# Will this change to a Trainium2 kernel pass its check?

The kernel runs 3 model parts in a row (ast, sdxl, stablelm) on the 8 cores of one Trainium2 chip. It is written with Tile and Bass and kept as a source tree under src/, which a build step joins into one file. The check builds it, runs it in the instruction-level simulator with the race detector on, and compares the outputs with a reference. The source before the change passes.

## The change

~~~diff
--- a/src/ast/layer.py
+++ b/src/ast/layer.py
@@ -4,7 +4,7 @@
 from src.common.attend import attend
 from src.common.consts import clear_qk, zero_row
 from src.common.dims import CORES, OWN
-def run(k, p, fillers, sdxl):
+def run(k, p, fillers, constants, sdxl):
     nc = k.nc
     clear_qk(k, p.Q, p.K, p.V)
     loaded = k.loaded("x", nc.vector)
@@ -15,7 +15,7 @@
         x = p.x_in if i == 0 else p.x
         qkv(k, p, i, x, [(x[:, a:z], tally, mark) for a, z, tally, mark in pieces], fillers.pop(0))
         p.ones = zero_row(k, p.Q)
-        attend(k, p, HEADS, window=26)
+        attend(k, p, HEADS, window=30, filler=constants if i == 0 else None)
         if i == 1:
             sdxl.load_wide(k, ("b_o",))
         pieces = out(k, p, i)
--- a/src/ast/plan.py
+++ b/src/ast/plan.py
@@ -7,7 +7,7 @@
 COLUMN_KEYS = ("g_a", "b_a", "b_q", "b_k", "g_m", "b_m", "b_up")
 WIDE_KEYS = ("b_v", "b_o", "b_down")
 def columns(k):
-    parts = [((key, i), k.ins[f"ast_{key}"][i, :]) for i in range(LAYERS) for key in COLUMN_KEYS]
+    parts = [(key, k.ins[f"ast_{key}"].rearrange("l n -> (l n)")) for key in COLUMN_KEYS]
     return Columns(k, "ast", KEPT + KEPT_PLAN["cols"][0], parts, SHARED + SHARED_PLAN["scratch"][0])
 def weights(k):
     out = []
--- a/src/common/arena.py
+++ b/src/common/arena.py
@@ -18,15 +18,15 @@
     recs=(27520, 64),
     onehot=(27584, 1024),
     nmc=(28608, 64),
-    nmcT=(28672, 576),
-    kvc=(29248, 832),
-    lm_tables=(30080, 512),
-    lm_cos=(30592, 672),
-    lm_sin=(31264, 672),
-    lm_masks=(31936, 512),
-    idle=(32448, 1024),
+    nmcT=(28672, 1152),
+    kvc=(29824, 832),
+    lm_tables=(30656, 512),
+    lm_cos=(31168, 672),
+    lm_sin=(31840, 672),
+    lm_masks=(32512, 512),
+    idle=(33024, 1024),
 )
-KEPT_BYTES = 33472
+KEPT_BYTES = 34048
 SHARED = KEPT + KEPT_BYTES
 SHARED_PLAN = dict(
     qT=(0, 1920),
@@ -45,7 +45,8 @@
     Vc=(35840, 3840),
     mem=(62208, 4096),
     memT=(51968, 4096),
-    PTc=(23296, 3840),
+    q2=(21760, 3840),
+    PTc=(39680, 3840),
     mix_tok=(27904, 2560),
     hT_all=(6400, 15360),
     sdxl_part=(21760, 15360),
--- a/src/common/attend.py
+++ b/src/common/attend.py
@@ -1,16 +1,18 @@
 from src.common.dims import ACTF, ALU, AXIS, BF16, HEAD, P, SCALE, UNIT
 from src.common.heads import mix_plan
 V_COLS = HEAD + 2
-def attend(k, p, heads, window):
+def attend(k, p, heads, window, filler=None):
     ex, nc = k.exchange, k.nc
     att = Attention(k, heads, p)
     k.stream.window(window, p.got["v"])
     def after_unit(u):
         k.dve.wait(nc.gpsimd, k.dve.at)
         ex.send("mix", mix_plan(heads, u, p.mixT, p.mix_in))
-    ready_qk = p.got["k"] + [p.got["q"], (k.pool, p.ones), (k.act, k.act.at)]
+    ready_qk = [p.got["k"], p.got["q"], (k.pool, p.ones), (k.act, k.act.at)]
     ex.sent("mix").wait(nc.vector, ex.sent("mix").at)
-    k.warm(14, k.arena.banks[7])
+    if filler:
+        filler()
+    k.warm(10, k.arena.banks[7])
     att.run(ready_qk, [p.got["v"]], after_unit)
     p.got["mix"] = ex.got("mix", 8 * heads.slots)
     nc.scalar.preload_act_table(ACTF.Gelu_apprx_tanh)
@@ -30,11 +32,12 @@
             tally.wait(nc.tensor, mark)
         last = len(self.h.units) - 1
         steps = [(u, tb, half) for u in range(last + 1) for tb in range(3) for half in range(2)]
-        def scores(n):
+        def scores(n, warm=0):
             for s in steps[:n]:
                 self.score(*s)
+                self.k.warm(warm, self.a_bank)
             del steps[:n]
-        scores(8)
+        scores(8, warm=1)
         self.row(0)
         lag = None
         for u in range(last + 1):
--- a/src/common/consts.py
+++ b/src/common/consts.py
@@ -12,9 +12,10 @@
 class Columns:
     def __init__(self, k, name, offset, parts, rows_at):
         self.k, self.name, self.parts, self.first = k, f"{name}_cols", parts, {}
-        total = 0
+        total, self.layer_cols = 0, {}
         for key, src in parts:
             self.first[key] = total
+            self.layer_cols[key] = src.shape[-1] // P // 2
             total += src.shape[-1] // P
         assert total <= P
         self.total = total
@@ -37,7 +38,8 @@
         for eng in (nc.vector, nc.scalar):
             k.dve.wait(eng, m)
     def get(self, key, start=0, n=1):
-        at = self.first[key] + start
+        key, layer = key if isinstance(key, tuple) else (key, 0)
+        at = self.first[key] + layer * self.layer_cols[key] + start
         return self.cols[:, at : at + n]
 def clear_qk(k, Q, K, V):
     nc = k.nc
--- a/src/common/core.py
+++ b/src/common/core.py
@@ -21,6 +21,8 @@
         self.idle_mark = self.dve.at
     def warm(self, n, bank):
         nc = self.nc
+        if not n:
+            return
         self.dve.wait(nc.tensor, self.idle_mark)
         bank.claim(nc.tensor)
         for _ in range(n):
--- a/src/common/qkv.py
+++ b/src/common/qkv.py
@@ -10,10 +10,6 @@
     for name, out, mine in (("k", p.kT, banks[0:2]), ("q", p.qT, banks[2:4])):
         channel_blocks(k, s, name, out, mine)
         plan = k_plan(s.heads, p.kT, p.K) if name == "k" else q_plan(s.heads, p.qT, p.Q)
-        if name == "k":
-            k.exchange.send(name, plan, ends=lambda d: f"k{d}")
-            p.got[name] = [k.exchange.got(f"k{d}", 1) for d in range(8)]
-            continue
         k.exchange.send(name, plan)
         p.got[name] = k.exchange.got(name, 8)
     for n, (entry, col, at, cols) in enumerate(s.pieces):
--- a/src/schedule.py
+++ b/src/schedule.py
@@ -25,7 +25,9 @@
     with section(k, "ast"):
         k.stream.add(stream_order(k, a, s, q))
         a.cols.load()
-        k.stream.window(31)
+        k.stream.window(2)
+        k.loaded("ast_cols", nc.sync)
+        k.stream.window(30)
         s.cols.load()
         q.cols.load()
         q.load_angles(k)
@@ -39,17 +41,18 @@
             memory.values(k, s)
         def warm():
             k.warm(8, k.arena.banks[5])
-        pieces = ast.run(k, a, [warm, warm, lambda: memory.turn(k, s), keys_values], s)
+        def constants():
+            s.cols.turn(k.arena.banks[5])
+            lm_plan.constants(k, q, *k.arena.banks[4:6])
+        pieces = ast.run(k, a, [warm, warm, lambda: memory.turn(k, s), keys_values], constants, s)
         ast.gather(k, a, y0_all)
         memory.send(k, s)
         s.load_wide(k, ("b_co", "b_down"))
     with section(k, "sdxl_attention", apart=(y0_all,)):
-        s.cols.turn(k.arena.banks[5])
         pieces = sdxl.attention(k, s, a.y0, pieces, a.x_mark)
         hand_over(k, y0_all, "y0", ranks=(0,))
     store(tc, outs[0], y0_all)
     with section(k, "sdxl"):
-        lm_plan.constants(k, q, *k.arena.banks[4:6])
         pieces = sdxl.rest(k, s, pieces)
     with section(k, "lm_heads", apart=(y1_all,)):
         lm.heads(k, q, pieces)
--- a/src/sdxl/cross_attention.py
+++ b/src/sdxl/cross_attention.py
@@ -1,93 +1,96 @@
 from src.common.dims import ACTF, ALU, AXIS, BF16, HEAD, OWN, P, SCALE
 from src.common.norm import layer_norm
-from src.common.qkv import Split, channel_blocks
+from src.common.proj import block_T
 from src.common.residual import project
-from src.sdxl.config import CHUNKS, EPS, HEADS, MEM, PIECES, WIDTH
-PARTS = ((0, 4), (4, 4), (8, 2))
-def sides(n):
-    return ((0, slice(0, HEAD), slice(0, n)), (1, slice(HEAD, P), slice(4, 4 + n)))
+from src.sdxl.config import CHUNKS, EPS, MEM, PIECES
+GROUPS = ((0, 4), (4, 4), (8, 2))
+V_COLS = HEAD + 1
 def queries(k, p, pieces):
-    cols = p.cols
+    nc, cols = k.nc, p.cols
     sources = [(p.x[:, a:z], tally, mark) for a, z, tally, mark in pieces]
     g, b = (lambda c: cols.get("g_c", c)), (lambda c: cols.get("b_c", c))
-    for tally, mark in layer_norm(k, p.x, sources, EPS, CHUNKS, g, b, k.arena.banks[6:8], on_act=3, filler=lambda: k.warm(8, k.arena.banks[5])):
-        tally.wait(k.nc.tensor, mark)
-    split = Split("sdxl", HEADS, CHUNKS, blocks=(("0", 5), ("1", 5)), pieces=PIECES)
-    k.exchange.sent("q").wait(k.nc.vector, k.exchange.sent("q").at)
-    channel_blocks(k, split, "cq", p.qT, k.arena.banks[0:2])
+    warm = lambda: k.warm(8, k.arena.banks[5])
+    for tally, mark in layer_norm(k, p.x, sources, EPS, CHUNKS, g, b, k.arena.banks[6:8], on_act=3, filler=warm):
+        tally.wait(nc.tensor, mark)
+    for half, bank in enumerate(k.arena.banks[0:2]):
+        w = k.stream.use(f"sdxl_cq{half}")
+        bank.claim(nc.tensor)
+        for j in range(5):
+            ins = block_T(k, bank.ap[:, j * OWN : (j + 1) * OWN], w, j * P, k.norm.hT, CHUNKS)
+        m = k.pe.tick(ins)
+        k.stream.release(f"sdxl_cq{half}", m)
+        k.pe.wait(nc.vector, m)
+        src = bank.ap[:, : 5 * OWN].rearrange("p (j n) -> p j n", j=5)
+        for side, rows in enumerate((slice(0, HEAD), slice(HEAD, P))):
+            k.dve.tick(nc.vector.tensor_copy(p.q2[rows, 5 * half : 5 * half + 5, side, :], src[rows]))
+        bank.give(k.dve)
     k.norm.hT_free = [(k.pe, k.pe.at)]
+    k.dve.wait(nc.tensor, k.dve.at)
 def scores(k, p, n):
     nc = k.nc
-    first, count = PARTS[n]
-    for side, rows, cols in sides(count):
-        bank = k.arena.banks[2 * (n % 2) + side]
-        bank.claim(nc.tensor)
-        for j in range(count):
-            out = bank.ap[:OWN, j * MEM : (j + 1) * MEM]
-            ins = nc.tensor.matmul(out, lhsT=p.qT[rows, first + j, :], rhs=p.KTc[rows, first + j, :], start=True, stop=True)
-        k.pe.wait(nc.vector, k.pe.tick(ins))
-        src = bank.ap[:OWN, : count * MEM].rearrange("t (j m) -> t j m", j=count)
-        k.dve.tick(nc.vector.tensor_reduce(p.nmc[:, n, cols], src, axis=AXIS.X, op=ALU.max, negate=True))
-        bank.give(k.dve)
+    bank = k.arena.banks[n % 2]
+    bank.claim(nc.tensor)
+    for j in range(4):
+        pair, side = 2 * n + j // 2, j % 2
+        ins = nc.tensor.matmul(bank.ap[:OWN, j * MEM : (j + 1) * MEM], lhsT=p.q2[:, pair, side, :], rhs=p.KTc[:, pair, :], start=True, stop=True)
+    k.pe.wait(nc.vector, k.pe.tick(ins))
+    src = bank.ap[:OWN].rearrange("t (j m) -> t j m", j=4)
+    k.dve.tick(nc.vector.tensor_reduce(p.nmc[:, 4 * n : 4 * n + 4], src, axis=AXIS.X, op=ALU.max, negate=True))
+    bank.give(k.dve)
     return k.dve.at
-def maxima(k, p, n, mark):
-    nc = k.nc
-    bank = k.arena.banks[7]
+def maxima(k, p, g, mark):
+    nc, bank = k.nc, k.arena.banks[7]
+    first, count = GROUPS[g]
     k.dve.wait(nc.tensor, mark)
     bank.claim(nc.tensor)
-    count = PARTS[n][1]
-    for _, rows, cols in sides(count):
-        out = bank.ap.bitcast(BF16)[rows.start : rows.start + count, :OWN]
-        ins = nc.tensor.transpose(out, p.nmc[:, n, cols], k.ident[:OWN, :OWN])
+    out = bank.ap.bitcast(BF16)[:count, : 2 * OWN]
+    for side in range(2):
+        src = p.nmc[:, 2 * first + side : 2 * (first + count) : 2]
+        ins = nc.tensor.transpose(out[:, side * OWN : (side + 1) * OWN], src, k.ident[:OWN, :OWN])
     k.pe.wait(nc.scalar, k.pe.tick(ins))
-    for _, rows, _ in sides(count):
-        part = slice(rows.start, rows.start + count)
-        k.act.tick(nc.scalar.copy(p.nmcT[part, n, :], bank.ap.bitcast(BF16)[part, :OWN]))
+    k.act.tick(nc.scalar.copy(p.nmcT[:count, g, :], out))
     bank.give(k.act)
     return k.act.at
-def probs(k, p, n, mark):
+def probs(k, p, g, mark):
     nc = k.nc
-    first, count = PARTS[n]
+    first, count = GROUPS[g]
     k.act.wait(nc.tensor, mark)
-    for side, rows, _ in sides(count):
-        bank = k.arena.banks[4 + side]
+    marks = []
+    for half in range(count // 2):
+        bank = k.arena.banks[2 + half]
         bank.claim(nc.tensor)
-        pick = slice(rows.start, rows.start + count)
-        for j in range(count):
-            out = bank.ap[:, j * OWN : (j + 1) * OWN]
-            nc.tensor.matmul(out, lhsT=p.KTc[rows, first + j, :], rhs=p.qT[rows, first + j, :], start=True, stop=False)
-            ins = nc.tensor.matmul(out, lhsT=p.onehot[pick, j, :], rhs=p.nmcT[pick, n, :], start=False, stop=True)
+        for j in range(2):
+            pair = first + 2 * half + j
+            out = bank.ap[:, j * 2 * OWN : (j + 1) * 2 * OWN]
+            nc.tensor.matmul(out, lhsT=p.KTc[:, pair, :], rhs=p.q2[:, pair].rearrange("p s n -> p (s n)"), start=True, stop=False)
+            ins = nc.tensor.matmul(out, lhsT=p.onehot[:, pair - first, :], rhs=p.nmcT[:, g, :], start=False, stop=True)
         k.pe.wait(nc.scalar, k.pe.tick(ins))
-        dst = p.PTc[:, 2 * first + side * count : 2 * first + (side + 1) * count, :]
-        src = bank.ap[:, : count * OWN].rearrange("r (j t) -> r j t", j=count)
-        k.act.tick(nc.scalar.activation(dst, src, ACTF.Exp, scale=SCALE))
+        dst = p.PTc[:, 2 * first + 4 * half : 2 * first + 4 * half + 4, :].rearrange("p h n -> p (h n)")
+        marks.append(k.act.tick(nc.scalar.activation(dst, bank.ap[:, : 4 * OWN], ACTF.Exp, scale=SCALE)))
         bank.give(k.act)
-    return k.act.at
-def values(k, p, n, mark):
+    return marks
+def values(k, p, g, marks):
     nc = k.nc
-    first, count = PARTS[n]
-    k.act.wait(nc.tensor, mark)
-    width = HEAD + 1
-    for side, _, _ in sides(count):
-        bank = k.arena.banks[2 * (n % 2) + side]
+    first, count = GROUPS[g]
+    for half in range(count // 2):
+        bank = k.arena.banks[4 + half]
+        k.act.wait(nc.tensor, marks[half])
         bank.claim(nc.tensor)
-        for j in range(count):
-            probs = p.PTc[:, 2 * first + side * count + j, :]
-            v = p.Vc[:, 2 * (first + j) + side, :width]
-            ins = nc.tensor.matmul(bank.ap[:OWN, j * width : (j + 1) * width], lhsT=probs, rhs=v, start=True, stop=True)
+        heads = slice(2 * first + 4 * half, 2 * first + 4 * half + 4)
+        for j in range(4):
+            h = heads.start + j
+            ins = nc.tensor.matmul(bank.ap[:OWN, j * V_COLS : (j + 1) * V_COLS], lhsT=p.PTc[:, h, :], rhs=p.Vc[:, h, :V_COLS], start=True, stop=True)
         k.pe.wait(nc.vector, k.pe.tick(ins))
-        src = bank.ap[:OWN, : count * width].rearrange("t (j e) -> t j e", j=count)
-        heads = slice(2 * first + side, 2 * (first + count), 2)
+        src = bank.ap[:OWN, : 4 * V_COLS].rearrange("t (j e) -> t j e", j=4)
         rec = p.rec[:, heads]
         k.dve.wait(nc.vector, k.dve.tick(nc.vector.reciprocal(rec, src[:, :, HEAD])))
-        wide = rec.unsqueeze(2).to_broadcast([OWN, count, HEAD])
+        wide = rec.unsqueeze(2).to_broadcast([OWN, 4, HEAD])
         k.dve.tick(nc.vector.tensor_tensor(p.mix_tok[:, heads, :], src[:, :, :HEAD], wide, op=ALU.mult))
         bank.give(k.dve)
     return k.dve.at
-def turn(k, p, n, mark):
-    nc = k.nc
-    first, count = PARTS[n]
-    bank = k.arena.banks[6]
+def turn(k, p, g, mark):
+    nc, bank = k.nc, k.arena.banks[6]
+    first, count = GROUPS[g]
     k.dve.wait(nc.tensor, mark)
     bank.claim(nc.tensor)
     out = bank.ap.bitcast(BF16)
@@ -100,27 +103,28 @@
     bank.give(k.act)
 def cross(k, p, pieces):
     nc = k.nc
+    k.pool.wait(nc.tensor, k.pool.at)
     queries(k, p, pieces)
-    k.loaded("sdxl_b_co", nc.vector)
-    xb_mark = k.dve.tick(nc.vector.tensor_tensor(p.xb[:], p.x[:], p.wide_of("b_co"), op=ALU.add))
-    k.dve.wait(nc.tensor, k.dve.at)
     tally, mark = p.got["memory"]
     tally.wait(nc.tensor, mark)
     k.exchange.sent("mix").wait(nc.vector, k.exchange.sent("mix").at)
     k.pe.wait(nc.scalar, k.pe.at)
-    marks = [scores(k, p, 0), scores(k, p, 1)]
-    rows = [maxima(k, p, 0, marks[0])]
+    marks = [scores(k, p, n) for n in range(4)]
+    rows = [maxima(k, p, 0, marks[1])]
+    marks.append(scores(k, p, 4))
     done = [probs(k, p, 0, rows[0])]
-    rows.append(maxima(k, p, 1, marks[1]))
-    marks.append(scores(k, p, 2))
+    rows.append(maxima(k, p, 1, marks[3]))
+    rows.append(maxima(k, p, 2, marks[4]))
     done.append(probs(k, p, 1, rows[1]))
-    rows.append(maxima(k, p, 2, marks[2]))
     m = values(k, p, 0, done[0])
     done.append(probs(k, p, 2, rows[2]))
     turn(k, p, 0, m)
     m = values(k, p, 1, done[1])
     turn(k, p, 1, m)
-    turn(k, p, 2, values(k, p, 2, done[2]))
+    m = values(k, p, 2, done[2])
+    k.loaded("sdxl_b_co", nc.vector)
+    xb_mark = k.dve.tick(nc.vector.tensor_tensor(p.xb[:], p.x[:], p.wide_of("b_co"), op=ALU.add))
+    turn(k, p, 2, m)
     k.act.wait(nc.tensor, k.act.at)
     return project(k, p, "sdxl_co", p.mix_in, CHUNKS, PIECES, k.arena.banks[0:4], xb_mark)
 
--- a/src/sdxl/layer.py
+++ b/src/sdxl/layer.py
@@ -1,6 +1,7 @@
 from src.common.attend import attend
 from src.common.consts import zero_row
 from src.common.dims import CORES, OWN
+from src.sdxl import memory
 from src.sdxl.config import HEADS
 from src.sdxl.cross_attention import cross
 from src.sdxl.mlp import mlp
@@ -10,6 +11,7 @@
     qkv(k, p, y0, pieces)
     p.ones = zero_row(k, p.Q)
     attend(k, p, HEADS, window=60)
+    memory.clear_q2(k, p)
     return out(k, p, y0)
 def rest(k, p, pieces):
     return mlp(k, p, cross(k, p, pieces))
--- a/src/sdxl/memory.py
+++ b/src/sdxl/memory.py
@@ -2,12 +2,18 @@
 from src.sdxl.config import CHUNKS, MEM, MEM_CHUNKS, OWN_KV
 def constants(k, p):
     nc = k.nc
-    k.pool.wait(nc.gpsimd, k.pool.at)
-    k.pool.tick(nc.gpsimd.memset(p.Vc[:, :, HEAD], 1.0))
-    for r in (0, HEAD):
-        src = k.ident[r : r + 4, r : r + 4].unsqueeze(2).to_broadcast([4, 4, P])
+    def pool(emit):
         k.pool.wait(nc.gpsimd, k.pool.at)
-        k.pool.tick(nc.gpsimd.tensor_copy(p.onehot[r : r + 4], src))
+        k.pool.tick(emit())
+    pool(lambda: nc.gpsimd.memset(p.Vc[:, :, HEAD], 1.0))
+    pool(lambda: nc.gpsimd.memset(p.nmcT[:], 0.0))
+    pool(lambda: nc.gpsimd.tensor_copy(p.onehot[:], k.ident[:, 0:4].unsqueeze(2).to_broadcast([P, 4, P])))
+def clear_q2(k, p):
+    nc = k.nc
+    k.pe.wait(nc.gpsimd, k.pe.at)
+    for side, rows in ((0, slice(HEAD, P)), (1, slice(0, HEAD))):
+        k.pool.wait(nc.gpsimd, k.pool.at)
+        k.pool.tick(nc.gpsimd.memset(p.q2[rows, :, side, :], 0.0))
 def turn(k, p):
     nc, banks, sums = k.nc, k.arena.banks, k.exchange.sent("sums")
     k.loaded("mem", nc.tensor)
--- a/src/sdxl/plan.py
+++ b/src/sdxl/plan.py
@@ -40,8 +40,9 @@
         self.KTc = a.shared("KTc", [P, CHUNKS, MEM], BF16)
         self.Vc = a.shared("Vc", [MEM, 2 * CHUNKS, HEAD + 2], BF16)
         self.onehot = a.kept("onehot", [P, 4, P], BF16)
-        self.nmc = a.kept("nmc", [OWN, 3, 8], BF16)
-        self.nmcT = a.kept("nmcT", [P, 3, OWN], BF16)
+        self.q2 = a.shared("q2", [P, CHUNKS, 2, OWN], BF16)
+        self.nmc = a.kept("nmc", [OWN, 2 * CHUNKS], BF16)
+        self.nmcT = a.kept("nmcT", [P, 3, 2 * OWN], BF16)
         self.PTc = a.shared("PTc", [P, 2 * CHUNKS, OWN], BF16)
         self.mix_tok = a.shared("mix_tok", [OWN, 2 * CHUNKS, HEAD], BF16)
         self.rec = a.kept("stats", [OWN, 2 * CHUNKS], F32, tag="sdxl_rec")
~~~

## Review

The change moves PTc, adds q2 to the shared plan, merges the k receive counts, and moves constants earlier. The memory plan is in src/common/arena.py. Which byte ranges do q2, PTc, nmcT and the other names take?

~~~text
$ cat -n src/common/arena.py | sed -n '1,80p'
1	from src.common.dims import BANK, BF16, F32, P
2	from src.common.tally import Slot
3	RING = 91 * 1024
4	KEPT = RING
5	KEPT_PLAN = dict(
6	    ident=(0, 256),
7	    cols=(256, 1024),
8	    wide=(1280, 9216),
9	    x=(10496, 5120),
10	    xb=(15616, 5120),
11	    xn=(20736, 2560),
12	    hT=(23296, 1920),
13	    mix_in=(25216, 1920),
14	    stats=(27136, 192),
15	    small=(27328, 64),
16	    nm2=(27392, 64),
17	    nmb=(27456, 64),
18	    recs=(27520, 64),
19	    onehot=(27584, 1024),
20	    nmc=(28608, 64),
21	    nmcT=(28672, 576),
22	    kvc=(29248, 832),
23	    lm_tables=(30080, 512),
24	    lm_cos=(30592, 672),
25	    lm_sin=(31264, 672),
26	    lm_masks=(31936, 512),
27	    idle=(32448, 1024),
28	)
29	KEPT_BYTES = 33472
30	SHARED = KEPT + KEPT_BYTES
31	SHARED_PLAN = dict(
32	    qT=(0, 1920),
33	    kT=(1920, 1920),
34	    v=(3840, 2560),
35	    Q=(6400, 3840),
36	    K=(10240, 4608),
37	    V=(14848, 3840),
38	    PT0=(18688, 4608),
39	    PT1=(23296, 4608),
40	    mixT=(27904, 2304),
41	    mixn0=(30208, 384),
42	    mixn1=(30592, 384),
43	    scratch=(30976, 2304),
44	    KTc=(33280, 2560),
45	    Vc=(35840, 3840),
46	    mem=(62208, 4096),
47	    memT=(51968, 4096),
48	    PTc=(23296, 3840),
49	    mix_tok=(27904, 2560),
50	    hT_all=(6400, 15360),
51	    sdxl_part=(21760, 15360),
52	    ast_hT=(39680, 2304),
53	    ast_hid=(41984, 4608),
54	    ast_part=(46592, 1536),
55	    ast_sums=(48128, 1536),
56	    sums_in=(39680, 17920),
57	    hid=(57600, 7680),
58	    act0=(65280, 768),
59	    act1=(66048, 768),
60	    lm_hT=(0, 10752),
61	    lm_xres=(10752, 1536),
62	    lm_mix_all=(12288, 10240),
63	    lm_q=(22528, 1344),
64	    lm_k=(23872, 1344),
65	    lm_t0=(25216, 1344),
66	    lm_t1=(26560, 1344),
67	    lm_spun0=(27904, 1344),
68	    lm_spun1=(29248, 1344),
69	    lm_Q=(30592, 2688),
70	    lm_K=(33280, 2688),
71	    lm_PT0=(35968, 1920),
72	    lm_PT1=(37888, 1920),
73	    lm_V=(39808, 1600),
74	    lm_mix=(41408, 1536),
75	    lm_mixT=(42944, 1280),
76	    lm_vT=(44224, 1344),
77	    lm_x_odd=(45568, 2560),
78	    lm_y=(48128, 1536),
79	    lm_rows=(49664, 12288),
80	)
~~~

The plan puts q2 at 21760 with 3840 bytes, inside the ranges of PT0 and PT1, and PTc at 39680 with 3840 bytes, inside sums_in and over ast_hT and the start of ast_hid. Hazards: q2 against PT0, PT1 and sdxl_part; PTc against sums_in. The change alters src/common/attend.py around the ready list, the warm-ups and the score steps. What does src/common/attend.py do with banks and the ready list?

~~~text
$ cat -n src/common/attend.py | sed -n '1,80p'
1	from src.common.dims import ACTF, ALU, AXIS, BF16, HEAD, P, SCALE, UNIT
2	from src.common.heads import mix_plan
3	V_COLS = HEAD + 2
4	def attend(k, p, heads, window):
5	    ex, nc = k.exchange, k.nc
6	    att = Attention(k, heads, p)
7	    k.stream.window(window, p.got["v"])
8	    def after_unit(u):
9	        k.dve.wait(nc.gpsimd, k.dve.at)
10	        ex.send("mix", mix_plan(heads, u, p.mixT, p.mix_in))
11	    ready_qk = p.got["k"] + [p.got["q"], (k.pool, p.ones), (k.act, k.act.at)]
12	    ex.sent("mix").wait(nc.vector, ex.sent("mix").at)
13	    k.warm(14, k.arena.banks[7])
14	    att.run(ready_qk, [p.got["v"]], after_unit)
15	    p.got["mix"] = ex.got("mix", 8 * heads.slots)
16	    nc.scalar.preload_act_table(ACTF.Gelu_apprx_tanh)
17	    k.warm(8, k.arena.banks[5])
18	class Attention:
19	    def __init__(self, k, heads, p):
20	        self.k, self.h = k, heads
21	        self.Q, self.K, self.V, self.mixT, self.PT, self.mixn = p.Q, p.K, p.V, p.mixT, p.PT, p.mixn
22	        b = k.arena.banks
23	        self.s_banks, self.t_banks, self.a_bank, self.r_bank = b[0:2], [b[2:4], b[4:6]], b[6], b[7]
24	        self.nm2, self.nmb, self.recs = p.maxima
25	        self.row_marks, self.t_marks, self.norm_marks = {}, {}, {}
26	    def run(self, ready_qk, ready_v, after_unit):
27	        nc = self.k.nc
28	        self.ready_v, self.after_unit = ready_v, after_unit
29	        for tally, mark in ready_qk:
30	            tally.wait(nc.tensor, mark)
31	        last = len(self.h.units) - 1
32	        steps = [(u, tb, half) for u in range(last + 1) for tb in range(3) for half in range(2)]
33	        def scores(n):
34	            for s in steps[:n]:
35	                self.score(*s)
36	            del steps[:n]
37	        scores(8)
38	        self.row(0)
39	        lag = None
40	        for u in range(last + 1):
41	            for j in range(3):
42	                self.probs(u, j)
43	                if lag is not None:
44	                    self.values(*lag)
45	                lag = (u, j)
46	                if j == 1 and u > 0:
47	                    self.turn(u - 1)
48	                if j == 1 and u < last:
49	                    self.row(u + 1)
50	                scores(4 if (u, j) == (0, 0) else 2)
51	        self.values(*lag)
52	        self.turn(last)
53	    def score(self, u, tb, half):
54	        k, nc = self.k, self.k.nc
55	        slot, q0, _ = self.h.units[u]
56	        bank = self.s_banks[half]
57	        bank.claim(nc.tensor)
58	        q = self.Q[:, q0 + tb * P : q0 + (tb + 1) * P]
59	        m = k.pe.tick(nc.tensor.matmul(bank.ap[:, :UNIT], lhsT=q, rhs=self.K[:, slot, half * UNIT : (half + 1) * UNIT], start=True, stop=True))
60	        k.pe.wait(nc.vector, m)
61	        k.dve.tick(nc.vector.tensor_reduce(self.nm2[:, u % 2, tb, half : half + 1], bank.ap[:, :UNIT], axis=AXIS.X, op=ALU.max, negate=True))
62	        bank.give(k.dve)
63	        if (tb, half) == (2, 1):
64	            k.dve.wait(nc.vector, k.dve.at)
65	            if u >= 2:
66	                k.pe.wait(nc.vector, self.row_marks[u - 2][0])
67	            nm = self.nm2[:, u % 2]
68	            k.dve.tick(nc.vector.tensor_tensor(self.nmb[:, u % 2, 0:3], nm[:, :, 0], nm[:, :, 1], op=ALU.min))
69	            self.row_marks[u] = [None, k.dve.at]
70	    def row(self, u):
71	        k, nc = self.k, self.k.nc
72	        _, q0, _ = self.h.units[u]
73	        k.dve.wait(nc.tensor, self.row_marks[u][1])
74	        self.r_bank.claim(nc.tensor)
75	        out = self.r_bank.ap[HEAD : HEAD + 1]
76	        for tb in range(3):
77	            ins = nc.tensor.matmul(out[:, tb * P : (tb + 1) * P], lhsT=self.nmb[:, u % 2, tb : tb + 1], rhs=k.ident[:], start=True, stop=True)
78	        m = self.row_marks[u][0] = k.pe.tick(ins)
79	        k.pe.wait(nc.scalar, m)
80	        self.row_marks[u][1] = k.act.tick(nc.scalar.copy(self.Q[HEAD : HEAD + 1, q0 : q0 + UNIT], out[:, :UNIT]))
~~~

The second part of attend.py holds the rest of the Attention class. Which engines write and read PT0 and PT1 at the end of attention, and which banks are used?

~~~text
$ cat -n src/common/attend.py | sed -n '80,148p'
80	        self.row_marks[u][1] = k.act.tick(nc.scalar.copy(self.Q[HEAD : HEAD + 1, q0 : q0 + UNIT], out[:, :UNIT]))
81	        self.r_bank.give(k.act)
82	    def probs(self, u, j):
83	        k, nc = self.k, self.k.nc
84	        slot, q0, _ = self.h.units[u]
85	        if j == 0:
86	            k.act.wait(nc.tensor, self.row_marks[u][1])
87	        pair = self.t_banks[(3 * u + j) % 2]
88	        for i, bank in enumerate(pair):
89	            bank.claim(nc.tensor)
90	            keys = self.K[:, slot, (2 * j + i) * P : (2 * j + i + 1) * P]
91	            ins = nc.tensor.matmul(bank.ap[:, :UNIT], lhsT=keys, rhs=self.Q[:, q0 : q0 + UNIT], start=True, stop=True)
92	        k.pe.wait(nc.scalar, k.pe.tick(ins))
93	        first = 2 + 2 * ((3 * u + j) % 2)
94	        src = k.arena.psum[:, first : first + 2, :UNIT]
95	        pt = self.PT[u % 2]
96	        if j == 0:
97	            pt.claim(nc.scalar)
98	        self.t_marks[u, j] = k.act.tick(nc.scalar.activation(pt.ap[:, 2 * j : 2 * j + 2, :], src, ACTF.Exp, scale=SCALE))
99	        for bank in pair:
100	            bank.give(k.act)
101	    def values(self, u, j):
102	        k, nc = self.k, self.k.nc
103	        slot, _, _ = self.h.units[u]
104	        if (u, j) == (0, 0):
105	            for tally, mark in self.ready_v:
106	                tally.wait(nc.tensor, mark)
107	        if j == 0:
108	            self.a_bank.claim(nc.tensor)
109	        k.act.wait(nc.tensor, self.t_marks[u, j])
110	        pt, n = self.PT[u % 2], HEAD + 1
111	        for c in (2 * j, 2 * j + 1):
112	            v = self.V[:, c, V_COLS * slot : V_COLS * slot + n]
113	            for tb in range(3):
114	                ins = nc.tensor.matmul(
115	                    self.a_bank.ap[:, tb * n : (tb + 1) * n],
116	                    lhsT=pt.ap[:, c, tb * P : (tb + 1) * P],
117	                    rhs=v,
118	                    start=(c, tb) == (0, 0),
119	                    stop=c == 5,
120	                    skip_group_check=True,
121	                )
122	        if j < 2:
123	            return
124	        k.pe.wait(nc.vector, k.pe.tick(ins))
125	        pt.give(k.pe)
126	        sums = self.a_bank.ap[:, : 3 * n].rearrange("t (b n) -> t b n", b=3)
127	        rec = self.recs[:, u % 2, 0:3]
128	        k.dve.wait(nc.vector, k.dve.tick(nc.vector.reciprocal(rec, sums[:, :, HEAD])))
129	        mixn = self.mixn[u % 2]
130	        mixn.claim(nc.vector)
131	        k.dve.tick(nc.vector.tensor_tensor(mixn.ap, sums[:, :, :HEAD], rec.unsqueeze(2).to_broadcast([P, 3, HEAD]), op=ALU.mult))
132	        self.a_bank.give(k.dve)
133	        self.norm_marks[u] = k.dve.at
134	    def turn(self, u):
135	        k, nc = self.k, self.k.nc
136	        slot, q0, _ = self.h.units[u]
137	        rows = self.h.mix_rows(slot)
138	        k.dve.wait(nc.tensor, self.norm_marks[u])
139	        self.r_bank.claim(nc.tensor)
140	        out, mixn = self.r_bank.ap.bitcast(BF16)[rows], self.mixn[u % 2]
141	        for tb in range(3):
142	            ins = nc.tensor.transpose(out[:, tb * P : (tb + 1) * P], mixn.ap[:, tb, :], k.ident[:])
143	        k.pe.wait(nc.vector, k.pe.tick(ins))
144	        mixn.give(k.pe)
145	        at = self.h.mix_col(slot) + (q0 - 2 * slot * UNIT)
146	        k.dve.tick(nc.vector.tensor_copy(self.mixT[rows, at : at + UNIT], out[:, :UNIT]))
147	        self.r_bank.give(k.dve)
148	        self.after_unit(u)
~~~

The arena lines give named offsets with no lifetime check in what was read, and Slot comes from tally.py; attention lets ACT write PT and PE read it, on banks 0 to 7. What do Slot.claim and Slot.give wait for, in particular a claim after a claim without a give, as the new warm on a_bank makes?

~~~text
$ cat -n src/common/tally.py | sed -n '1,26p'
1	class Tally:
2	    def __init__(self, tc, name):
3	        self.sem = tc.alloc_semaphore(name)
4	        self.at = 0
5	        self.seen = {}
6	    def tick(self, ins, by=1):
7	        ins.then_inc(self.sem, by)
8	        self.at += by
9	        return self.at
10	    def expect(self, by):
11	        self.at += by
12	        return self.at
13	    def wait(self, eng, mark):
14	        if mark > self.seen.get(eng.engine, 0):
15	            eng.wait_ge(self.sem, mark)
16	            self.seen[eng.engine] = mark
17	class Slot:
18	    def __init__(self, ap):
19	        self.ap = ap
20	        self.credits = []
21	    def claim(self, eng):
22	        for tally, mark in self.credits:
23	            tally.wait(eng, mark)
24	        self.credits = []
25	    def give(self, tally, mark=None):
26	        self.credits.append((tally, tally.at if mark is None else mark))
~~~

The attend lines take p.got["k"] as a list of eight pairs before the change, and one pair after it. How does src/common/exchange.py build semaphores with ends, and which increments can a count of 8 on one semaphore receive?

~~~text
$ cat -n src/common/exchange.py | sed -n '1,60p'
1	from concourse import bass
2	from src.common.chip import ARMS, ENGINES, FAR, NEAR, place_of, rank_of
3	from src.common.dims import CORES
4	from src.common.tally import Tally
5	PORTS = 32
6	class Exchange:
7	    def __init__(self, k):
8	        self.k, self.nc = k, k.nc
9	        self.arrivals, self.departures = {}, {}
10	    def arrived(self, name):
11	        if name not in self.arrivals:
12	            self.arrivals[name] = Tally(self.k.tc, f"arrived_{name}")
13	        return self.arrivals[name]
14	    def sent(self, name):
15	        if name not in self.departures:
16	            self.departures[name] = Tally(self.k.tc, f"sent_{name}")
17	        return self.departures[name]
18	    def send(self, name, plan, distances=range(CORES), ends=None):
19	        ends = ends or (lambda d: name)
20	        for d in distances:
21	            self.arrived(ends(d))
22	        counts, idle = set(), []
23	        for arm in self.nc.gpsimd.switch_core_id(n=ARMS):
24	            me = rank_of(arm)
25	            transfers = []
26	            for mask, group in ((NEAR, range(0, 4)), (FAR, range(4, 8))):
27	                pieces = []
28	                for d in group:
29	                    if d not in distances:
30	                        continue
31	                    moves = plan(me, me ^ d)
32	                    end = dict(write_sem=self.arrived(ends(d)).sem, **place_of(arm, me ^ d))
33	                    moves = [m for src, dst in moves for m in cut(src, dst)]
34	                    if mask == FAR:
35	                        moves = moves[len(moves) // 2 :] + moves[: len(moves) // 2]
36	                    pieces += [([src], [bass.Dst(dst, **end)]) for src, dst in moves]
37	                if pieces:
38	                    transfers.append(bass.RemoteDMATransfer(dma_engine_mask=mask, pieces=pieces))
39	            if transfers:
40	                self.nc.gpsimd.remote_dma_fused(transfers, local_sem=self.sent(name).sem)
41	                counts.add(ENGINES * len(transfers))
42	            else:
43	                idle.append(rank_of(arm))
44	        assert len(counts) == 1, (name, counts)
45	        if idle:
46	            for arm in self.nc.gpsimd.switch_core_id(n=ARMS):
47	                if rank_of(arm) in idle:
48	                    self.nc.gpsimd.sem_inc(self.sent(name).sem, max(counts))
49	        self.sent(name).expect(counts.pop())
50	    def got(self, name, senders):
51	        return self.arrived(name), self.arrived(name).expect(ENGINES * senders)
52	    def drain(self, *names):
53	        for name, tally in self.departures.items():
54	            if not names or name in names:
55	                tally.wait(self.nc.gpsimd, tally.at)
56	def cut(src, dst):
57	    side = dst if "SB" in str(dst.space) else src
58	    first, n = side.start_partition(), side.shape[0]
59	    edges = [0] + [e for e in range(1, n) if (first + e) % PORTS == 0] + [n]
60	    return [(src[a:z], dst[a:z]) for a, z in zip(edges, edges[1:])]
~~~

Which offsets do the sdxl columns, their rows and rec get in src/sdxl/plan.py?

~~~text
$ cat -n src/sdxl/plan.py | sed -n '1,66p'
1	from src.common.arena import KEPT, KEPT_PLAN, SHARED, SHARED_PLAN
2	from src.common.consts import Columns
3	from src.common.dims import BF16, CORES, F32, HEAD, OWN, P, TOKENS, UNIT
4	from src.common.stream import Entry, Side, rows
5	from src.common.tally import Slot
6	from src.sdxl.config import CHUNKS, MEM, MEM_CHUNKS, OWN_BLOCKS, OWN_HIDDEN, OWN_KV, WIDTH
7	COLUMN_KEYS = ("g_a", "b_a", "g_c", "b_c", "g_m", "b_m", "b_gate", "b_up")
8	WIDE_KEYS = ("b_o", "b_co", "b_down")
9	def halves(k, key):
10	    w = k.ins[f"sdxl_w_{key}"]
11	    return [Entry(f"sdxl_{key}{i}", rows(w, 0, CHUNKS, 640 * i, 640), CHUNKS, 640) for i in range(2)]
12	def memory_weights(k):
13	    return [Entry(f"sdxl_{key}", rows(k.ins[f"sdxl_w_{key}"], 0, MEM_CHUNKS), MEM_CHUNKS, OWN_KV) for key in ("ck", "cv")]
14	def weights(k):
15	    out = []
16	    for key in ("k", "q", "v", "o", "cq", "co"):
17	        out += halves(k, key)
18	    for key in ("gate", "up"):
19	        out.append(Entry(f"sdxl_{key}", rows(k.ins[f"sdxl_w_{key}"], 0, CHUNKS), CHUNKS, OWN_HIDDEN))
20	    out.append(Entry("sdxl_down", rows(k.ins["sdxl_w_down"], 0, OWN_BLOCKS), OWN_BLOCKS, WIDTH))
21	    return out
22	class Plan:
23	    def __init__(self, k, ast):
24	        a = k.arena
25	        self.got = ast.got
26	        self.cols = self.columns(k)
27	        self.x = a.kept("x", [OWN, WIDTH], F32, tag="sdxl_x")
28	        self.xb = a.kept("xb", [OWN, WIDTH], F32, tag="sdxl_xb")
29	        self.y1 = a.kept("x", [OWN, WIDTH], BF16, tag="sdxl_y1")
30	        self.wide = a.kept("wide", [OWN, len(WIDE_KEYS), WIDTH], BF16, tag="sdxl_wide")
31	        self.qT, self.kT = (a.shared(n, [P, CHUNKS, OWN], BF16, tag=f"sdxl_{n}") for n in ("qT", "kT"))
32	        self.v = a.shared("v", [OWN, WIDTH], BF16, tag="sdxl_v")
33	        self.Q, self.K, self.V, self.PT, self.mixn, self.mix_in = ast.Q, ast.K, ast.V, ast.PT, ast.mixn, ast.mix_in
34	        self.maxima = ast.maxima
35	        self.mixT = a.shared("mixT", [P, 3 * UNIT], BF16, tag="sdxl_mixT")
36	        self.mem = a.shared("mem", [MEM, MEM_CHUNKS * P], BF16)
37	        self.memT = a.shared("memT", [P, MEM_CHUNKS, MEM], BF16)
38	        self.k_own = a.kept("kvc", [P, 2, MEM], BF16, tag="k_own")
39	        self.v_own = a.put("v_own", [MEM, OWN_KV], BF16, KEPT + KEPT_PLAN["kvc"][0] + 512)
40	        self.KTc = a.shared("KTc", [P, CHUNKS, MEM], BF16)
41	        self.Vc = a.shared("Vc", [MEM, 2 * CHUNKS, HEAD + 2], BF16)
42	        self.onehot = a.kept("onehot", [P, 4, P], BF16)
43	        self.nmc = a.kept("nmc", [OWN, 3, 8], BF16)
44	        self.nmcT = a.kept("nmcT", [P, 3, OWN], BF16)
45	        self.PTc = a.shared("PTc", [P, 2 * CHUNKS, OWN], BF16)
46	        self.mix_tok = a.shared("mix_tok", [OWN, 2 * CHUNKS, HEAD], BF16)
47	        self.rec = a.kept("stats", [OWN, 2 * CHUNKS], F32, tag="sdxl_rec")
48	        self.hT_all = a.shared("hT_all", [P, CORES, CHUNKS, OWN], BF16)
49	        self.acts = [Slot(a.shared(f"act{i}", [P, UNIT], BF16)[:]) for i in range(2)]
50	        self.hid = a.shared("hid", [P, OWN_BLOCKS, TOKENS], BF16)
51	        self.part = a.shared("sdxl_part", [P, 6, WIDTH], BF16)
52	        self.sums_in = a.put("sums_in", [OWN, CORES, WIDTH], BF16, SHARED + SHARED_PLAN["sums_in"][0] - 2 * WIDTH)
53	    def wide_of(self, key):
54	        return self.wide[:, WIDE_KEYS.index(key), :]
55	    def columns(self, k):
56	        parts = [(key, k.ins[f"sdxl_{key}"][:]) for key in COLUMN_KEYS]
57	        return Columns(k, "sdxl", KEPT + KEPT_PLAN["cols"][0] + 480, parts, SHARED + SHARED_PLAN["scratch"][0] + 256)
58	    def early_items(self, k):
59	        return [
60	            Side("mem", lambda: k.side("mem", self.mem[:], k.ins["sdxl_mem"][:, :]), 4096),
61	            *memory_weights(k),
62	        ]
63	    def load_wide(self, k, keys):
64	        k.dve.wait(k.nc.sync, k.dve.at)
65	        for key in keys:
66	            k.side(f"sdxl_{key}", self.wide_of(key), k.ins[f"sdxl_{key}"][:].partition_broadcast(OWN))
~~~

The schedule lines of the change turn k.stream.window(31) into window(2), a wait on nc.sync, and window(30). What does the argument of window count in src/common/stream.py, and what can a wait on nc.sync hold back?

~~~text
$ cat -n src/common/stream.py | sed -n '1,73p'
1	from src.common.arena import RING
2	from src.common.dims import P
3	from src.common.tally import Tally
4	SEMAPHORES = 20
5	class Entry:
6	    def __init__(self, name, src, chunks, cols):
7	        self.name, self.src, self.chunks, self.cols = name, src, chunks, cols
8	        self.bytes = 2 * chunks * cols
9	        self.offset = self.ap = self.mark = None
10	        self.freed = None
11	class Side:
12	    def __init__(self, name, emit, size):
13	        self.name, self.emit, self.bytes = name, emit, size
14	class Stream:
15	    def __init__(self, k):
16	        self.k, self.nc = k, k.nc
17	        self.sems = [Tally(k.tc, f"load{i}") for i in range(SEMAPHORES)]
18	        self.queue, self.resident = [], []
19	        self.head = 0
20	        self.count = 0
21	        self.by_name, self.users, self.late = {}, {}, []
22	    def add(self, items):
23	        self.queue += items
24	        for e in items:
25	            assert e.name not in self.by_name, e.name
26	            self.by_name[e.name] = e
27	    def use(self, name, eng=None):
28	        e = self.by_name[name]
29	        while e.ap is None:
30	            self.late.append(self.queue[0].name)
31	            assert self._next(), f"{name}: the ring is too small for this order"
32	        e.tally.wait(eng or self.nc.tensor, e.mark)
33	        return e.ap
34	    def release(self, name, mark=None):
35	        self.by_name[name].freed = self.k.pe.at if mark is None else mark
36	    def window(self, kilobytes, *after):
37	        left = 1024 * kilobytes
38	        while self.queue and self.queue[0].bytes <= left:
39	            size = self.queue[0].bytes
40	            for tally, mark in after:
41	                tally.wait(self.nc.sync, mark)
42	            if not self._next():
43	                return
44	            left -= size
45	    def _room(self, need):
46	        at = self.head if self.head + need <= RING else 0
47	        return at, [r for r in self.resident if r.offset < at + need and r.offset + r.bytes > at]
48	    def _next(self):
49	        e = self.queue[0]
50	        if isinstance(e, Side):
51	            self.queue.pop(0)
52	            e.emit()
53	            return True
54	        at, over = self._room(e.bytes)
55	        tally = self.sems[self.count % SEMAPHORES]
56	        before = over + [r for r in self.users.get(tally, []) if r not in over]
57	        if any(r.freed is None for r in before):
58	            return False
59	        self.queue.pop(0)
60	        for r in before:
61	            self.k.pe.wait(self.nc.sync, r.freed)
62	        self.resident = [r for r in self.resident if r not in over] + [e]
63	        self.users[tally] = [e]
64	        e.offset, e.tally = at, tally
65	        flat = self.k.arena.ring[:, at // 2 : at // 2 + e.bytes // 2]
66	        e.ap = flat.rearrange("p (c m) -> p c m", c=e.chunks)
67	        e.mark = tally.tick(self.nc.sync.dma_start(out=e.ap, in_=e.src), 16)
68	        self.head = at + e.bytes
69	        self.count += 1
70	        return True
71	def rows(w, first, chunks, col=0, cols=None):
72	    cols = w.shape[-1] if cols is None else cols
73	    return w[first * P : (first + chunks) * P, col : col + cols].rearrange("(c p) m -> p c m", p=P)
~~~

These lines showed that the k exchange would count like the q exchange, that window takes whole items, and that a second claim waits for nothing. The arena plan gives ast_hT, ast_hid and x their places. Which byte sizes do the items of src/ast/plan.py have for window(2), and where does a.y0 lie against PTc and q2?

~~~text
$ cat -n src/ast/plan.py | sed -n '1,55p'
1	from src.ast.config import CHUNKS, LAYERS, OWN_BLOCKS, WIDTH
2	from src.common.arena import KEPT, KEPT_PLAN, SHARED, SHARED_PLAN
3	from src.common.consts import Columns
4	from src.common.dims import BF16, F32, HEAD, OWN, P, TOKENS, UNIT
5	from src.common.stream import Entry, Side, rows
6	from src.common.tally import Slot
7	COLUMN_KEYS = ("g_a", "b_a", "b_q", "b_k", "g_m", "b_m", "b_up")
8	WIDE_KEYS = ("b_v", "b_o", "b_down")
9	def columns(k):
10	    parts = [((key, i), k.ins[f"ast_{key}"][i, :]) for i in range(LAYERS) for key in COLUMN_KEYS]
11	    return Columns(k, "ast", KEPT + KEPT_PLAN["cols"][0], parts, SHARED + SHARED_PLAN["scratch"][0])
12	def weights(k):
13	    out = []
14	    for i in range(LAYERS):
15	        for key in ("k", "q", "v", "o"):
16	            w = k.ins[f"ast_w_{key}"][i]
17	            out.append(Entry(f"ast{i}_{key}", rows(w, 0, CHUNKS), CHUNKS, WIDTH))
18	        up, down = k.ins["ast_w_up"][i], k.ins["ast_w_down"][i]
19	        out += [Entry(f"ast{i}_up{j}", rows(up, 0, CHUNKS, WIDTH * j, WIDTH), CHUNKS, WIDTH) for j in range(2)]
20	        out += [Entry(f"ast{i}_down{j}", rows(down, CHUNKS * j, CHUNKS), CHUNKS, WIDTH) for j in range(2)]
21	    return out
22	class Plan:
23	    def __init__(self, k):
24	        a = k.arena
25	        self.x_in = a.put("x_in", [OWN, WIDTH], BF16, SHARED + SHARED_PLAN["PT1"][0])
26	        self.x = a.kept("x", [OWN, WIDTH], F32, tag="ast_x")
27	        self.xb = a.kept("xb", [OWN, WIDTH], F32, tag="ast_xb")
28	        self.y0 = a.put("ast_y0", [OWN, WIDTH], BF16, KEPT + KEPT_PLAN["x"][0] + 3072)
29	        self.wide = a.kept("wide", [OWN, 2 * len(WIDE_KEYS), WIDTH], BF16, tag="ast_wide")
30	        self.qT, self.kT, self.v = (a.shared(n, s, BF16, tag=f"ast_{n}") for n, s in (("qT", [P, 6, OWN]), ("kT", [P, 6, OWN]), ("v", [OWN, WIDTH])))
31	        self.Q = a.shared("Q", [P, 5 * UNIT], BF16)
32	        self.K = a.shared("K", [P, 3, TOKENS], BF16)
33	        self.V = a.shared("V", [P, 6, 3 * (HEAD + 2)], BF16)
34	        self.mixT = a.shared("mixT", [P, TOKENS], BF16, tag="ast_mixT")
35	        self.mix_in = a.kept("mix_in", [P, 10, OWN], BF16)
36	        self.maxima = (a.kept("nm2", [P, 2, 3, 2], F32), a.kept("nmb", [P, 2, 4], BF16), a.kept("recs", [P, 2, 4], F32))
37	        self.mixn = [Slot(a.shared(f"mixn{i}", [P, 3, HEAD], BF16)[:]) for i in range(2)]
38	        self.PT = [Slot(a.shared(f"PT{i}", [P, 6, UNIT], BF16)[:]) for i in range(2)]
39	        self.hT_all = a.shared("ast_hT", [P, 2, CHUNKS, OWN], BF16)
40	        self.hid = a.shared("ast_hid", [P, OWN_BLOCKS, 2 * OWN], BF16)
41	        self.acts = None
42	        self.part = a.shared("ast_part", [OWN, WIDTH], BF16)
43	        self.sums_in = a.shared("ast_sums", [OWN, WIDTH], BF16)
44	        self.got = {}
45	        self.cols = columns(k)
46	    def wide_of(self, key, layer):
47	        return self.wide[:, WIDE_KEYS.index(key) * 2 + layer, :]
48	    def load_wide(self, k, i, keys=WIDE_KEYS):
49	        for key in keys:
50	            k.side(f"{key}{i}", self.wide_of(key, i), k.ins[f"ast_{key}"][i, :].partition_broadcast(OWN))
51	    def items(self, k):
52	        first = [Side("x", lambda: k.side("x", self.x_in[:], k.ins["ast_x"][:, :]), 1536)]
53	        w = weights(k)
54	        wide = [Side(f"ast_wide{i}{key}", lambda i=i, key=key: self.load_wide(k, i, (key,)), 1536) for i in range(LAYERS) for key in WIDE_KEYS]
55	        return first + w[0:3] + wide[0:1] + w[3:4] + wide[1:3] + w[4:10] + wide[3:4] + w[10:12] + wide[4:6] + w[12:]
~~~

window(2) takes x alone. The arena puts q2 and KTc inside sdxl_part, and PTc inside sums_in, which starts 2560 bytes below 39680. In src/sdxl/mlp.py, who writes sdxl_part and sums_in, and after which waits?

~~~text
$ cat -n src/sdxl/mlp.py | sed -n '1,79p'
1	from src.common.dims import ALU, CORES, OWN, P
2	from src.common.heads import token_runs
3	from src.common.mlp import Mlp, biased, hidden, share
4	from src.sdxl.config import CHUNKS, EPS, OWN_BLOCKS, PIECES
5	ORDER = (3, 4, 5, 0, 1, 2)
6	def mlp(k, p, pieces):
7	    cols = p.cols
8	    c = Mlp(
9	        "sdxl",
10	        CHUNKS,
11	        OWN_BLOCKS,
12	        gated=True,
13	        pieces=PIECES,
14	        eps=EPS,
15	        gain=lambda c: cols.get("g_m", c),
16	        shift=lambda c: cols.get("b_m", c),
17	        bias=lambda name, m: cols.get(f"b_{name}", m),
18	        wide=("sdxl_b_down", p.wide_of("b_down")),
19	        groups=(((0, 1), "pair"), ((2, 3), "die"), ((4, 5, 6, 7), "far")),
20	        entry=lambda name, m: (f"sdxl_{name}", m, m == OWN_BLOCKS - 1),
21	        window=60,
22	        on_act=3,
23	        lands_on=("q", "k", "v", "mix", "memory"),
24	    )
25	    share(k, p, c, pieces)
26	    xb_mark = biased(k, p, c)
27	    hidden(k, p, c)
28	    partial(k, p)
29	    return collect(k, p, xb_mark)
30	def partial(k, p):
31	    nc, banks = k.nc, k.arena.banks
32	    w = k.stream.use("sdxl_down")
33	    n = 0
34	    for tb in ORDER:
35	        for _, _, at, cols in PIECES:
36	            bank = banks[n % 6]
37	            bank.claim(nc.tensor)
38	            for m in range(OWN_BLOCKS):
39	                lhsT = p.hid[:, m, tb * P : (tb + 1) * P]
40	                ins = nc.tensor.matmul(bank.ap[:, :cols], lhsT=lhsT, rhs=w[:, m, at : at + cols], start=m == 0, stop=m == OWN_BLOCKS - 1)
41	            eng, tally = ((nc.vector, k.dve), (nc.scalar, k.act))[n % 2]
42	            k.pe.wait(eng, k.pe.tick(ins))
43	            dst, src = p.part[:, tb, at : at + cols], bank.ap[:, :cols]
44	            tally.tick(nc.vector.tensor_copy(dst, src) if tally is k.dve else nc.scalar.copy(dst, src))
45	            bank.give(tally)
46	            n += 1
47	        for slot in range(1, CORES):
48	            if (OWN * slot + OWN - 1) // P == tb:
49	                for tally in (k.dve, k.act):
50	                    tally.wait(nc.gpsimd, tally.at)
51	                send_slot(k, p, slot)
52	    k.stream.release("sdxl_down")
53	def send_slot(k, p, slot):
54	    runs = token_runs(0, at=OWN * slot)
55	    moves = [(p.part[q : q + n, chunk, :], p.sums_in[row : row + n, slot, :]) for row, n, chunk, q in runs]
56	    k.exchange.send("sums", lambda me, to: moves, distances=(slot,), ends=lambda d: "sums_far" if d > 3 else "sums_near")
57	def collect(k, p, xb_mark):
58	    nc, ex, out = k.nc, k.exchange, []
59	    far, near = ex.got("sums_far", 4), ex.got("sums_near", 3)
60	    for tally in (k.dve, k.act):
61	        tally.wait(nc.tensor, tally.at)
62	    banks = k.arena.banks[0:4]
63	    for first, slots, got in ((True, (4, 5, 6, 7), far), (False, (1, 2, 3), near)):
64	        got[0].wait(nc.tensor, got[1])
65	        for (_, _, at, cols), bank in zip(PIECES, banks):
66	            part = slice(at, at + cols)
67	            if first:
68	                bank.claim(nc.tensor)
69	                nc.tensor.matmul(bank.ap[:OWN, :cols], lhsT=k.ident[:OWN, :OWN], rhs=p.part[:OWN, 0, part], start=True, stop=False)
70	            for s in slots:
71	                ins = nc.tensor.matmul(bank.ap[:OWN, :cols], lhsT=k.ident[:OWN, :OWN], rhs=p.sums_in[:, s, part], start=False, stop=s == 3)
72	            if not first:
73	                k.pe.wait(nc.vector, k.pe.tick(ins))
74	                k.dve.wait(nc.vector, xb_mark)
75	                m = k.dve.tick(nc.vector.tensor_tensor(p.y1[:, part], bank.ap[:OWN, :cols], p.xb[:, part], op=ALU.add))
76	                bank.give(k.dve)
77	                out.append((at, at + cols, k.dve, m))
78	    p.x_mark = k.dve.at
79	    return out
~~~

The arena puts PTc inside sums_in and q2 inside sdxl_part, which other cores or the MLP fill after share. In src/common/mlp.py, which waits does share put before its sends, so that the sums of another core come after this core's cross-attention?

~~~text
$ cat -n src/common/mlp.py | sed -n '1,80p'
1	from src.common.dims import ACTF, ALU, OWN, P
2	from src.common.norm import layer_norm
3	class Mlp:
4	    def __init__(self, layer, chunks, blocks, gated, pieces, eps, gain, shift, bias, wide, groups, entry, window, on_act, lands_on=()):
5	        self.on_act, self.lands_on = on_act, lands_on
6	        self.layer, self.chunks, self.blocks, self.gated, self.pieces = layer, chunks, blocks, gated, pieces
7	        self.eps, self.gain, self.shift, self.bias, self.wide = eps, gain, shift, bias, wide
8	        self.groups, self.entry, self.window = groups, entry, window
9	        self.width = chunks * P
10	def share(k, p, c, pieces, filler=None):
11	    nc, ex = k.nc, k.exchange
12	    sources = [(p.x[:, a:z], tally, mark) for a, z, tally, mark in pieces]
13	    out = p.hT_all[:, 0]
14	    sent = ex.sent(c.groups[-1][1])
15	    for eng in (nc.vector, nc.scalar):
16	        sent.wait(eng, sent.at)
17	    p.h_ready = layer_norm(k, p.x, sources, c.eps, c.chunks, c.gain, c.shift, k.arena.banks[6:8], c.on_act, out=out, filler=filler)
18	    for tally, mark in p.h_ready:
19	        tally.wait(nc.gpsimd, mark)
20	    if c.lands_on:
21	        ex.drain(*c.lands_on)
22	    src = out.rearrange("p c n -> p (c n)")
23	    names = {s: name for slots, name in c.groups for s in slots if s}
24	    to_slot = lambda me, to: [(src, p.hT_all[:, me ^ to].rearrange("p c n -> p (c n)"))]
25	    ex.send(c.groups[-1][1], to_slot, distances=list(names), ends=lambda d: names[d])
26	    for slots, name in c.groups:
27	        p.got[name] = ex.got(name, sum(1 for s in slots if s))
28	def biased(k, p, c):
29	    k.loaded(c.wide[0], k.nc.vector)
30	    return k.dve.tick(k.nc.vector.tensor_tensor(p.xb[:, : c.width], p.x[:, : c.width], c.wide[1], op=ALU.add))
31	def hidden(k, p, c):
32	    nc, banks = k.nc, k.arena.banks
33	    unit = 0
34	    k.warm(5, banks[5])
35	    names = ("gate", "up") if c.gated else ("up",)
36	    for tally, mark in p.h_ready:
37	        tally.wait(nc.tensor, mark)
38	    for slots, got in c.groups:
39	        tally, mark = p.got[got]
40	        tally.wait(nc.tensor, mark)
41	        if slots is c.groups[-1][0]:
42	            k.stream.window(c.window, (tally, mark))
43	        n = len(slots)
44	        cols = slice(slots[0] * OWN, (slots[-1] + 1) * OWN)
45	        for m in range(c.blocks):
46	            out = p.hid[:, m, cols]
47	            for i, name in enumerate(names):
48	                bank = banks[(len(names) * unit + i) % 6]
49	                entry, block, last = c.entry(name, m)
50	                w = k.stream.use(entry)
51	                bank.claim(nc.tensor)
52	                for j in range(c.chunks):
53	                    ins = nc.tensor.matmul(
54	                        bank.ap[:, : n * OWN].rearrange("p (r n) -> p r n", r=n),
55	                        lhsT=w[:, j, block * P : (block + 1) * P],
56	                        rhs=p.hT_all[:, slots[0] : slots[-1] + 1, j, :],
57	                        start=j == 0,
58	                        stop=j == c.chunks - 1,
59	                    )
60	                mark = k.pe.tick(ins)
61	                if last and slots is c.groups[-1][0]:
62	                    k.stream.release(entry, mark)
63	                bias, src = c.bias(name, m), bank.ap[:, : n * OWN]
64	                if i == 0:
65	                    act = p.acts[unit % 2] if c.gated else None
66	                    k.pe.wait(nc.scalar, mark)
67	                    if c.gated:
68	                        act.claim(nc.scalar)
69	                    a = k.act.tick(nc.scalar.activation(act.ap[:, : n * OWN] if c.gated else out, src, ACTF.Gelu_apprx_tanh, bias=bias))
70	                    bank.give(k.act)
71	                else:
72	                    k.pe.wait(nc.vector, mark)
73	                    k.act.wait(nc.vector, a)
74	                    k.dve.tick(nc.vector.scalar_tensor_tensor(out, src, bias, act.ap[:, : n * OWN], ALU.add, ALU.mult))
75	                    bank.give(k.dve)
76	                    act.give(k.dve)
77	            unit += 1
78	    nc.scalar.preload_act_table(ACTF.Exp)
79	    for tally in (k.act, k.dve):
80	        tally.wait(nc.tensor, tally.at)
~~~

The lines showed share waiting on Pool before hT leaves. Still open are the ast_hT source read under PTc and the strided nmc transpose. Does the check on the changed kernel pass?

## Verdict

1. The change zero-pads queries into q2, moves PTc to 39680, counts k on one semaphore and turns constants inside the first attention.
2. q2 (21760 to 25600) overlaps PT0 and PT1. attend.py 109-124 has PE read PT before its tick; clear_q2 waits for pe.at. PE waits for Pool before queries and for DVE after them. hT_all ends at 21760; sdxl_part is written after PE results.
3. PTc overlaps sums_in. sdxl/mlp.py sends sums after hidden, which waits for every core's hT; share sends hT after the cross-attention. PTc also covers ast_hT, whose slot 0 is a send source (common/mlp.py 22-25). No wait on that departure was read; the partner's arrival and returned sums likely order it. Open, and the heaviest risk.
4. k: attend.py 29-30 waits for k and q together before mix leaves; the next k follows mix from all eight cores, likely as safe as q, which already counts to eight senders.
5. nmcT and onehot: zero rows come from Pool, ordered through PE; head order and marks 1, 3, 4 match the groups.
6. window(2) takes x (1536 bytes), and the wait on sync concerns loads issued earlier. Warm-ups claim bank 6 before values restarts it.
7. Open: strided transposes, which likely fit.

Forecast: passes.

## The check

~~~text
tile_stack_ast_sdxl_stablelm.py: 37 modules, 1995 lines
Relative error of output 0 in the simulator: 3.789e-03
Relative error of output 1 in the simulator: 4.638e-03
Relative error of output 2 in the simulator: 4.653e-03
1 passed
~~~

## What the pass rests on

The check passed, which closes the capacity and the transposes but not why. clear_q2 runs in the sdxl_attention section and its PE reader in the sdxl section, with a new k.pool.wait between them. Do the lines of src/common/section.py order engines at the boundary of two sections, so that this wait would be redundant?

~~~text
$ cat -n src/common/section.py | sed -n '1,25p'
1	from contextlib import contextmanager
2	from src.common.dims import CORES
3	from src.common.chip import ARMS, rank_of
4	from src.common.tally import Tally
5	@contextmanager
6	def section(k, name, apart=()):
7	    fin = Tally(k.tc, f"done_{name}")
8	    done = {(fin.sem, 1): [t[:] for t in k.arena.placed if t not in apart] + [k.arena.psum[:]] + [t[:] for t in k.dram if t not in apart]}
9	    k.section_done = done
10	    with k.tc.tile_critical(name=name, done=done):
11	        pool = k.nc.gpsimd
12	        for t in k.arena.placed + k.dram:
13	            pool.clobber_nop([pool.lower_ap(t[:])])
14	        yield
15	        for tally in (k.pe, k.act, k.dve, k.pool):
16	            tally.wait(pool, tally.at)
17	        pool.sem_inc(fin.sem, 1)
18	def hand_over(k, tensor, name, ranks=range(CORES)):
19	    nc, arrived = k.nc, k.exchange.arrived(name)
20	    fin = Tally(k.tc, f"handed_{name}")
21	    for arm in nc.gpsimd.switch_core_id(n=ARMS):
22	        if rank_of(arm) in ranks:
23	            nc.gpsimd.wait_ge(arrived.sem, arrived.at)
24	    nc.gpsimd.sem_inc(fin.sem, 1)
25	    k.section_done[fin.sem, 1] = [tensor[:]]
~~~

Between clear_q2 and cross stands out of src/sdxl/self_attention.py. Does any line there make PE wait, directly or through DVE or ACT, on something that Pool does after clear_q2?

~~~text
$ cat -n src/sdxl/self_attention.py | sed -n '1,38p'
1	from src.common.dims import ALU
2	from src.common.norm import layer_norm
3	from src.common.qkv import Split, kqv
4	from src.common.residual import project
5	from src.sdxl.config import CHUNKS, EPS, HEADS, PIECES, WIDTH
6	WRAP = 768
7	def qkv(k, p, y0, pieces):
8	    cols = p.cols
9	    marks = [(y0[:, a:z], tally, mark) for a, z, tally, mark in pieces]
10	    marks.append((y0[:, : WIDTH - WRAP], *marks[-1][1:]))
11	    ready = layer_norm(
12	        k,
13	        y0,
14	        marks,
15	        EPS,
16	        WRAP // 128,
17	        lambda c: cols.get("g_a", c),
18	        lambda c: cols.get("b_a", c),
19	        k.arena.banks[6:8],
20	        on_act=2,
21	        filler=lambda: k.warm(8, k.arena.banks[5]),
22	        targets=lambda b: [b, b + 6] if b < 4 else [b],
23	    )
24	    for tally, mark in ready:
25	        tally.wait(k.nc.tensor, mark)
26	    kqv(k, p, Split("sdxl", HEADS, CHUNKS, blocks=(("0", 5), ("1", 5)), pieces=PIECES, on_act=("q",)), k.arena.banks)
27	def out(k, p, y0):
28	    nc, ex = k.nc, k.exchange
29	    bias = p.wide_of("b_o")
30	    k.loaded("sdxl_b_o", nc.vector)
31	    k.dve.wait(nc.vector, p.x_mark)
32	    k.dve.tick(nc.vector.tensor_tensor(p.xb[:, :WRAP], y0[:, :], bias[:, :WRAP], op=ALU.add))
33	    m = k.dve.tick(nc.vector.tensor_tensor(p.xb[:, WRAP:], y0[:, : WIDTH - WRAP], bias[:, WRAP:], op=ALU.add))
34	    tally, mark = p.got["mix"]
35	    k.stream.window(80, (tally, mark))
36	    tally.wait(nc.tensor, mark)
37	    ex.sent("y0").wait(nc.vector, ex.sent("y0").at)
38	    return project(k, p, "sdxl_o", p.mix_in, CHUNKS, PIECES, k.arena.banks[0:4], m)
~~~

self_attention.py and section.py hold part of the code between the two ends of q2; out also calls project from src/common/residual.py. Which lines over src/ wait on the Pool tally or tick it?

~~~text
$ grep -rnE 'pool\.(wait|tick|at)|k\.pool|clear_q2|p\.q2' src
src/sdxl/layer.py:14:    memory.clear_q2(k, p)
src/sdxl/memory.py:6:        k.pool.wait(nc.gpsimd, k.pool.at)
src/sdxl/memory.py:7:        k.pool.tick(emit())
src/sdxl/memory.py:11:def clear_q2(k, p):
src/sdxl/memory.py:15:        k.pool.wait(nc.gpsimd, k.pool.at)
src/sdxl/memory.py:16:        k.pool.tick(nc.gpsimd.memset(p.q2[rows, :, side, :], 0.0))
src/sdxl/cross_attention.py:25:            k.dve.tick(nc.vector.tensor_copy(p.q2[rows, 5 * half : 5 * half + 5, side, :], src[rows]))
src/sdxl/cross_attention.py:35:        ins = nc.tensor.matmul(bank.ap[:OWN, j * MEM : (j + 1) * MEM], lhsT=p.q2[:, pair, side, :], rhs=p.KTc[:, pair, :], start=True, stop=True)
src/sdxl/cross_attention.py:65:            nc.tensor.matmul(out, lhsT=p.KTc[:, pair, :], rhs=p.q2[:, pair].rearrange("p s n -> p (s n)"), start=True, stop=False)
src/sdxl/cross_attention.py:106:    k.pool.wait(nc.tensor, k.pool.at)
src/common/norm.py:12:        k.pool.tick(k.nc.gpsimd.memset(self.small[:, 7:8], -0.5))
src/common/norm.py:27:    k.pool.wait(nc.gpsimd, k.pool.at)
src/common/norm.py:28:    k.pool.wait(V, k.pool.tick(nc.gpsimd.tensor_tensor(rs, rs, b.small[:, 7:8], op=ALU.pow)))
src/common/section.py:15:        for tally in (k.pe, k.act, k.dve, k.pool):
src/common/consts.py:4:    m = k.pool.tick(nc.gpsimd.memset(ident[:], 1.0))
src/common/consts.py:5:    k.pool.wait(nc.gpsimd, m)
src/common/consts.py:6:    k.pool.tick(
src/common/consts.py:11:    k.ident_mark = k.pool.at
src/common/consts.py:31:        k.pool.wait(nc.tensor, k.ident_mark)
src/common/consts.py:54:    k.pool.wait(nc.gpsimd, k.pool.at)
src/common/consts.py:55:    return k.pool.tick(nc.gpsimd.memset(Q[64:65], 0.0))
src/common/attend.py:11:    ready_qk = [p.got["k"], p.got["q"], (k.pool, p.ones), (k.act, k.act.at)]
src/stablelm/layer.py:19:        k.pool.wait(eng, k.pool.at)
src/stablelm/plan.py:97:        k.pool.wait(k.nc.gpsimd, k.pool.at)
src/stablelm/plan.py:98:        k.pool.tick(emit())
src/stablelm/attention.py:83:    k.pool.wait(nc.tensor, k.pool.at)
src/stablelm/heads.py:35:            m = k.pool.tick(nc.gpsimd.tensor_tensor(t, raw, p.cos[:, :POSITIONS], op=ALU.mult))
src/stablelm/heads.py:39:            k.pool.wait(nc.vector, m)
~~~

Those lines showed that norm.py 27-28 makes DVE wait for a Pool tick issued after clear_q2, so the PE wait on Pool at line 106 likely backs up an existing order. section.py showed Pool waiting for the pe, act, dve and pool tallies at the end of a section. The place of PTc looks more decisive: does the kernel fail with PTc back at 23296?

The move of PTc to 39680 keeps it off q2, which fills 21760 to 25600. At 23296, heads 0 to 7 of PTc take 23296 to 24832, since a head takes 192 bytes; q2 pairs take 384 bytes, so these are pairs 4 to 7. ACT writes them in probs(0), before the nmcT copy of maxima(1) for which PE waits in probs(1). PE then reads overwritten pairs 4 to 7 of q2, a bad read rather than a race.

~~~diff
--- a/src/common/arena.py
+++ b/src/common/arena.py
@@ -46,7 +46,7 @@
     mem=(62208, 4096),
     memT=(51968, 4096),
     q2=(21760, 3840),
-    PTc=(39680, 3840),
+    PTc=(23296, 3840),
     mix_tok=(27904, 2560),
     hT_all=(6400, 15360),
     sdxl_part=(21760, 15360),
~~~

Bad read: the simulator should stop at the probs matmul of src/sdxl/cross_attention.py line 65, reading q2 bytes last written through PTc, with the text "potentially conflicting with"; no RaceCondition should come first.

~~~text
tile_stack_ast_sdxl_stablelm.py: 37 modules, 1995 lines
E   concourse.bass_interp.WorkerFailure: Worker process crashed during simulation: 1 (exit code 1), 2 (exit code 1), 3 (exit code 1), 4 (exit code 1), 5 (exit code 1), 6 (exit code 1), 7 (exit code 1), 8 (exit code 1)
E   Worker 1 raised RuntimeError: Attempt to read data for sbuf tensor timed_kernel/q2_144 (id: 57) accessed memory that's potentially conflicting with
E     - timed_kernel/PTc_147 (debug: Some(OpDebugInfo(OpDebugInfoData { op_name: None, tensorizer_id: None, filename: Some("tile_stack_ast_sdxl_stablelm.py"), lineno: Some(212), bass_funcname: Some("common_arena__Arena.put"), kernel_name: Some("test_tile_stack_ast_sdxl_stablelm:timed_kernel"), 
E    [len(self.mem_ids) = 99]
E   caused by RuntimeError: in instruction I-9965: OpDebugInfo(OpDebugInfoData { op_name: None, tensorizer_id: None, filename: Some("tile_stack_ast_sdxl_stablelm.py"), lineno: Some(1172), bass_funcname: Some("sdxl_cross_attention__probs"), kernel_name: Some("test_tile_stack_ast_sdxl_stablelm:timed_kernel"), 
E   (The other workers' errors are in this exception's `raised`, and on stderr.)
1 failed
~~~

## Why

In src/common/arena.py the change places the new q2 at 21760 to 25600 and moves PTc from 23296 to 39680, so the two share no bytes, and the check passed. In src/sdxl/cross_attention.py, ACT writes heads 0 to 7 of PTc in probs(0), before PE reads pairs 4 to 7 of q2 in probs(1). At 23296 those heads lie on those pairs: with PTc put back there, the run stopped in probs, at a read of q2 potentially conflicting with PTc; the message names no pair. The runs do not isolate the Pool wait before the queries, the single k semaphore, the earlier constants, or the ast_hT send against PTc. In these versions, PTc held where its bytes carried nothing the cross-attention had still to read, and failed where it overwrote parts of q2 still to be read.

Read before the verdict: src/common/arena.py:1-80, src/common/attend.py:1-80, src/common/attend.py:80-148, src/common/tally.py:1-26, src/common/exchange.py:1-60, src/sdxl/plan.py:1-66, src/common/stream.py:1-73, src/ast/plan.py:1-55, src/sdxl/mlp.py:1-79, src/common/mlp.py:1-80.
